# Will this change to a Trainium2 kernel pass its check?

The kernel runs 3 model parts in a row (gptneo, difft, gpt2xl) on the 8 cores of one Trainium2 chip. It is written with Tile and Bass and kept as a source tree under src/, which a build step joins into one file. The check builds it, runs it in the instruction-level simulator with the race detector on, and compares the outputs with a reference. The source before the change passes.

## The change

~~~diff
--- a/src/common/sems.py
+++ b/src/common/sems.py
@@ -6,7 +6,7 @@
     "at_pe", "at_v", "at_x",
     "ex_pe", "ex_v", "ex_a",
     "res", "res_pe", "fin",
-    "cut_pe", "cut_v", "cut_a", "tab_pe", "tab_v",
+    "cut_v", "tab_pe", "tab_v",
     "hc", "rt_v", "ds_pe", "ds_v", "ds_x", "ds_w", "dw_pe", "dw_v", "dm_a", "sg_a",
     "in_v", "in_a", "q_v", "xa_pe", "xa_v", "xa_a", "f_v", "f_a", "f_r",
     "tx0", "tx1", "txh0", "txh1", "txy", "txx",
--- a/src/difft/plan.py
+++ b/src/difft/plan.py
@@ -48,7 +48,8 @@
         *(Load("d_w" + n, getattr(m, "d_w" + n)[:], matrix(k, n), gate) for n in "qkv"), Load("d_wo", m.d_wo[:], matrix(k, "o", E), gate),
     ]
 def gate_loads(k, gate):
-    return [Load("d_gate", k.m.d_gate[:], matrix(k, "mgate"), gate), Load("d_up", k.m.d_up[:], matrix(k, "mup"), gate)]
-def down_load(k, gate):
-    return [Load("d_dn", k.m.d_dn[:], matrix(k, "mdown"), gate)]
+    return [Load("d_gate", k.m.d_gate[:], matrix(k, "mgate"), gate)]
+def ffn_loads(k, gate):
+    gate = [*gate, (k.s.ag_i1, 16)]
+    return [Load("d_up", k.m.d_up[:], matrix(k, "mup"), gate), Load("d_dn", k.m.d_dn[:], matrix(k, "mdown"), gate)]
 
--- a/src/difft/prep.py
+++ b/src/difft/prep.py
@@ -1,22 +1,23 @@
-from src.common.ctx import ACT, ALU, BF16
+from src.common.ctx import ACT, ALU, BF16, G
 from src.common.stream import landed
 from src.difft.config import CUT, E, MIX_GAIN, T
 from src.loads import J
 def cut(k, at, n):
-    m, s, dve = k.m, k.s, k.dve
+    m, s, dve, b = k.m, k.s, k.dve, n % G
     lam = m.lamc[:].rearrange("p (i j) -> p i j", j=2)
     dve.tensor_tensor(out=m.lamp[:], in0=lam[:, :, 0], in1=lam[:, :, 1], op=ALU.mult).then_inc(s.cut_v, 1)
     k.pe.wait_ge(s.cut_v, 1)
-    k.pe.matmul(k.bank[7][:, :2], m.ones[:E, :], m.lamp[:], start=True, stop=True).then_inc(s.cut_pe, 1)
-    k.act.wait_ge(s.cut_pe, 1)
-    k.act.activation(out=m.lame[:], in_=k.bank[7][:, :2], func=ACT.Exp).then_inc(s.cut_a, 1)
-    dve.wait_ge(s.cut_a, 1)
+    k.pe.wait_ge(s.gfree[b], n // G)
+    k.pe.matmul(k.bank[b][:, :2], m.ones[:E, :], m.lamp[:], start=True, stop=True).then_inc(s.gfull[b], 1)
+    k.act.wait_ge(s.gfull[b], n // G + 1)
+    k.act.activation(out=m.lame[:], in_=k.bank[b][:, :2], func=ACT.Exp).then_inc(s.gfree[b], 1)
+    dve.wait_ge(s.gfree[b], n // G + 1)
     dve.memset(m.cutv[:], 1.0).then_inc(s.cut_v, 1)
     dve.wait_ge(s.cut_v, 2)
     dve.scalar_tensor_tensor(
         out=m.cutv[:, 1:2], in0=m.lame[:, 1:2], scalar=-CUT, in1=m.lame[:, 0:1], op0=ALU.add, op1=ALU.subtract
     ).then_inc(s.cut_v, 1)
-    k.pe.wait_ge(s.cut_a, 1)
+    return n + 1
 def tables(k, at, n):
     m, s, pe, dve = k.m, k.s, k.pe, k.dve
     for name in ("cos0", "cos1", "sin0", "sin1"):
--- a/src/gpt2xl/plan.py
+++ b/src/gpt2xl/plan.py
@@ -11,12 +11,12 @@
             t[r, 2 * (A * r + i) + 1, i] = 1
         t[r, :, A] = r == 7
     return t.reshape(8 * 128, 8)
-def matrices(k, keys, qkv, out, up, down):
+def matrices(k, keys, qkv, out):
     arena.row(k, keys, ("x_k", [128, B * 2, 128], BF16))
     arena.row(k, qkv, ("x_wq", [P, C, COLS], BF16), ("x_wk", [P, C, COLS], BF16), ("x_wv", [P, C, COLS], BF16))
     arena.row(k, qkv, ("x_v", [128, B * 2, 128], BF16))
-    arena.row(k, up, ("x_up", [P, C, HID], BF16))
-    arena.row(k, down, ("x_dn", [128, M, D], BF16))
+    arena.row(k, keys, ("x_up", [P, C, HID], BF16))
+    arena.row(k, qkv, ("x_dn", [128, M, D], BF16))
     return arena.row(k, out, ("x_wo", [128, HP, D], BF16), ("yrow", [80, 2048], BF16))
 def work(k, at):
     at = arena.row(k, at, ("xo", [16, 1536], BF16))
@@ -57,9 +57,10 @@
     return cache(k, "k", k.m.x_k[:], gate)
 def value_load(k, gate):
     return cache(k, "v", k.m.x_v[:], gate)
-def up_load(k, gate):
-    return tall("x_up", k.m.x_up[:], rows(k, "up"), gate)
-def down_loads(k, gate):
+def up_load(k):
+    return tall("x_up", k.m.x_up[:], rows(k, "up"), [(k.s.xa_pe, 1)])
+def down_loads(k):
+    gate = [(k.s.xa_pe, 4)]
     down = k.ins["gpt2xl_w_down"]
     return [
         Load("x_dn", k.m.x_dn[:, : M - 1, :], down[: HID - LAST, :].rearrange("(c p) n -> p c n", p=128), gate),
--- a/src/gptneo/exchange.py
+++ b/src/gptneo/exchange.py
@@ -13,9 +13,10 @@
     m, s = k.m, k.s
     e, q = E[f"o{g}"], Q[f"o{g}"]
     x = m.res[:, :, tokens(g)]
+    if e == 0:
+        k.pe.wait_ge(s.res, 2)
+        k.dve.wait_ge(s.res, 2)
     ps = own.fold(k, e, (getattr(s, f"a2a_o{g}"), exchange.SENDERS), [m.recv[:, t, :] for t in GROUPS[g]], m.sel16, 128, C, A)
-    if e == 0:
-        k.dve.wait_ge(s.res, 2)
     own.add(k, e, x, ps, x)
     own.sums(k, e, q, x, 128, C, mean=True)
 def attn_norm(k, at, n, g, load):
--- a/src/layout.py
+++ b/src/layout.py
@@ -45,7 +45,7 @@
     qkv = dplan.attention(k, front)
     first = qkv + 24576
     ends = [dplan.first(k, first) - up, dplan.gates(k, up) - down, dplan.work(k, down) - end]
-    ends.append(xplan.matrices(k, front, qkv, first, up, gather) - up)
+    ends.append(xplan.matrices(k, front, qkv, first) - up)
     ends.append(xplan.work(k, down + 12800) - end)
     print("layout", end, k.nc.sbuf_usable_end - k.base - end, ends)
     assert max(ends) <= 0
--- a/src/schedule.py
+++ b/src/schedule.py
@@ -54,23 +54,25 @@
         if t == 2:
             for i in range(1, 7):
                 steps.insert(2 * i, (consts.vectors, i))
-            steps += [(consts.settle,), (dprep.cut,)]
+            steps.append((consts.settle,))
         if t == 3:
             steps.insert(3, (own_in.load, 0))
             steps.insert(8, (own_in.load, 1))
         steps = [s for s in steps if len(s) == 1 or s[0] is consts.vectors or 0 <= s[1] < neo.T]
+        if t == 3:
+            steps.insert(10, (exchange.attn_fold, 0))
         if t == 4:
-            steps.insert(0, (exchange.attn_fold, 0))
-            steps.insert(5, (exchange.attn_norm, 0, False))
+            steps = [
+                (qkv.queries, 4), (exchange.attn_norm, 0, False), (qkv.keys, 4), (attn.scores, 3), (qkv.values, 4), (attn.weights, 3), (attn.mix, 3), (oproj.tile, 3)
+            ]
         n = go(k, at, n, *steps)
     return n
 def feed(k, at, n):
     up, down = (lambda g, j: (ffn.up, g, j)), (lambda g, u: (ffn.down, g, u))
     n = go(
-        k, at, n, (attn.scores, 4), (attn.weights, 4), (attn.mix, 4), up(0, 0), (oproj.tile, 4), (load, dplan.attention_loads, ("o", 4)),
-        (load, xplan.qkv_loads, ("o", 4)), up(0, 1), up(0, 2), (exchange.attn_fold, 1), up(0, 3),
-        (exchange.attn_norm, 1, True), down(0, 0), down(0, 1), (exchange.attn_fold, 2), down(0, 2), down(0, 3), (exchange.attn_norm, 2, True),
-        *(down(0, u) for u in range(4, 8)),
+        k, at, n, (attn.scores, 4), (dprep.cut,), up(0, 0), (attn.weights, 4), up(0, 1), (attn.mix, 4), up(0, 2), (oproj.tile, 4),
+        (load, dplan.attention_loads, ("o", 4)), (load, xplan.qkv_loads, ("o", 4)), (exchange.attn_fold, 1), up(0, 3), (exchange.attn_norm, 1, True),
+        down(0, 0), down(0, 1), down(0, 2), (exchange.attn_fold, 2), down(0, 3), down(0, 4), (exchange.attn_norm, 2, True), *(down(0, u) for u in range(5, 8)),
     )
     n = go(
         k, at, n, *(up(1, j) for j in range(4)), (dex.enter_fold, 0), down(1, 0), (dex.enter_norm, 0, True), *(down(1, u) for u in range(1, 4)),
@@ -81,7 +83,7 @@
         k, at, n, (dqkv.heads, 0, q), (dqkv.heads, 0, kk), (dqkv.turn, 0, q), (dqkv.values, 0), (dqkv.turn, 0, kk), up(2, 0), (own.fetch,),
         (dattn.scores, 0), (dattn.weights, 0), up(2, 1), (dattn.turn, 0), up(2, 2), (own.fetch,), (dattn.mix, 0), up(2, 3),
         (load, dplan.gate_loads, ("up", 2)), (dattn.out, 0), down(2, 0), (doproj.tile, 0), (dex.enter_fold, 1), down(2, 1),
-        (dex.enter_norm, 1, True), down(2, 2), down(2, 3), (load, dplan.down_load, ("dn", 2)), (load, xplan.out_load, ("do", 0)),
+        (dex.enter_norm, 1, True), down(2, 2), down(2, 3), (load, dplan.ffn_loads, ("dn", 2)), (load, xplan.out_load, ("do", 0)),
     )
 def difft(k, at, n):
     q, kk = 0, 1
@@ -96,16 +98,13 @@
         k, at, n, (dqkv.heads, 2, q), (dqkv.heads, 2, kk), (dqkv.turn, 2, q), (dqkv.values, 2), (dqkv.turn, 2, kk), (dex.fold_out, 0), (xenter.send,),
         (dattn.scores, 3), (rows.publish, 0, k.m.y0T[:], E["d2"], k.y0s[:, :, :]), (dattn.weights, 3), (dattn.turn, 3), (dattn.mix, 3),
         (dex.attn_fold, 1), (dattn.out, 3), (doproj.tile, 3), (load, xplan.key_load, ("do", 3)), (dex.attn_norm, 1, False), (xenter.norm, False),
-        (xenter.pick,), (xqkv.project,), (load, xplan.value_load, ("xq",)), (dex.attn_fold, 2), (dex.attn_norm, 2, False),
-        *((xkeys.turn, u) for u in range(12)),
+        (xenter.pick,), (xqkv.project,), (load, xplan.value_load, ("xq",)), (dex.attn_fold, 2), (dex.attn_norm, 2, False), *(up(1, c) for c in range(4)),
     )
-    n = go(
-        k, at, n, up(1, 0), (xattn.scores,), up(1, 1), (xattn.softmax,), up(1, 2), up(1, 3), (xattn.mix,), down(1, 0), (xblocks.oproj,),
-        (rows.arrived, 0), down(1, 1), down(1, 2), (xex.attn_out,), *(down(1, u) for u in range(3, 6)), *(up(2, c) for c in range(4)),
-    )
-    end = [(k.s.gfree[at["gu", 2, 3] % G], at["gu", 2, 3] // G + 1)]
+    keys = lambda first: [(xkeys.turn, u) for u in range(first, first + 4)]
     return go(
-        k, at, n, (load, lambda k: xplan.up_load(k, end)), (dex.fold_out, 1), down(2, 0), down(2, 1), down(2, 2), (load, xplan.down_loads, ("gd", 2)),
+        k, at, n, *keys(0), down(1, 0), down(1, 1), *keys(4), down(1, 2), down(1, 3), *keys(8), down(1, 4), (xattn.scores,), (load, xplan.up_load),
+        down(1, 5), (xattn.softmax,), up(2, 0), up(2, 1), (own.fetch,), (xattn.mix,), (load, xplan.down_loads), up(2, 2), (xblocks.oproj,), up(2, 3),
+        (rows.arrived, 0), (dex.fold_out, 1), down(2, 0), (xex.attn_out,), down(2, 1), down(2, 2),
     )
 def gpt2xl(k, at, n):
     go(
~~~

## Review

The change moves x_up and x_dn onto the rows of keys and qkv, drops the cut_pe and cut_a semaphores, moves dprep.cut onto a rotating bank, and reorders the schedule. What does the placement in src/layout.py look like?

~~~text
$ cat -n src/layout.py | sed -n '1,80p'
1	from src.common import arena, consts, sems
2	from src.common.ctx import BF16, F32
3	from src.difft import config as dif
4	from src.difft import plan as dplan
5	from src.gpt2xl import config as xl
6	from src.gpt2xl import plan as xplan
7	from src.gptneo import config as neo
8	from src.gptneo import plan as nplan
9	def take(k):
10	    sems.take(k)
11	    place(k)
12	    arena.banks(k)
13	    consts.views(k)
14	def place(k):
15	    k.base = (k.nc.sbuf_usable_end - k.nc.sbuf_bytes_remaining + 31) // 32 * 32
16	    part = arena.row(
17	        k, 0,
18	        ("cb", [128, consts.COLS], BF16), ("ident", [128, 128], F32), ("hsel", [128, 2], F32), ("ones", [128, 128], F32), ("eps", [128, 1], F32),
19	        ("vc1", [128, neo.VECS], F32), ("vc2", [128, dif.VECS], F32), ("vc3", [xl.P, xl.VECS], F32), ("vc4", [128, xl.VECS4], F32), ("vc5", [xl.LAST, 1], F32),
20	        ("lamc", [dif.E, 4], F32), ("lamp", [dif.E, 2], F32), ("lame", [128, 2], F32), ("cutv", [128, 2], F32),
21	        ("x_core", [128, 8], F32), ("selown", [128, xl.A], BF16), ("x3", [128, xl.D], BF16),
22	        ("ex_sq", [128, 512], F32), ("ex_ta", [128, 512], F32), ("ex_st", [128, 64], F32), ("ex_mm", [128, 64], F32),
23	        ("ex_var", [128, 32], F32), ("ex_ln", [128, 32], F32), ("ex_rs", [128, 32], F32), ("hown0", [128, 512], BF16), ("hown1", [128, 512], BF16),
24	        ("res", [128, neo.C, neo.T * neo.A], F32), ("y0T", [128, neo.C, neo.T * neo.A], BF16),
25	    )
26	    recv = arena.row(k, part, ("part0", [128, 2, 2048], BF16), ("part1", [128, 2, 2048], BF16))
27	    arena.row(k, part, ("cst", [128, consts.COLS], F32), ("vrow0", [32, 128], BF16))
28	    arena.row(
29	        k, recv + 16384,
30	        ("vrow1", [neo.VECS - 32, 128], BF16), ("vrow2", [dif.VECS, 128], BF16), ("lamr", [4, dif.E], BF16),
31	        ("vrow3", [xl.VECS, xl.P], BF16), ("vrow4", [xl.VECS4, 128], BF16), ("vrow5", [1, xl.LAST], BF16),
32	    )
33	    gather = arena.row(k, recv, ("recv", [128, 5, 2048], BF16))
34	    arena.row(k, recv + 1024, ("d_recv", [128, 5, dif.D], BF16))
35	    arena.row(k, recv + 16384, ("x_recv", [xl.B, xl.D], BF16))
36	    front = arena.row(
37	        k, gather, ("hT0", [128, 8, 16, 32], BF16), ("hT1", [128, 8, 16, 32], BF16), ("hT2", [128, 8, 16, 16], BF16), ("hid", [128, 8, 2, 128], BF16)
38	    )
39	    arena.row(k, gather + 12288, ("xrow", [80, 2048], BF16))
40	    arena.row(k, gather + 4096, ("d_h0", [128, 8, 12, 16], BF16))
41	    arena.row(k, gather + 8192, ("d_h1", [128, 8, 12, 32], BF16))
42	    arena.row(k, gather + 16384, ("d_h2", [128, 8, 12, 16], BF16))
43	    up = nplan.front(k, front)
44	    down, end = nplan.ffn(k, up, up + 32768)
45	    qkv = dplan.attention(k, front)
46	    first = qkv + 24576
47	    ends = [dplan.first(k, first) - up, dplan.gates(k, up) - down, dplan.work(k, down) - end]
48	    ends.append(xplan.matrices(k, front, qkv, first, up, gather) - up)
49	    ends.append(xplan.work(k, down + 12800) - end)
50	    print("layout", end, k.nc.sbuf_usable_end - k.base - end, ends)
51	    assert max(ends) <= 0
~~~

The diff shows x_up moving onto x_k at front and x_dn moving onto x_wq and x_v at qkv; src/layout.py line 46 puts first, where x_wo lies, at qkv plus 24576. What are the constants in the config files and the group constant G?

~~~text
$ grep -rnE '^[A-Z][A-Za-z0-9_, ]* = ' src
src/gptneo/config.py:2:T, D, C = 5, 2048, 16
src/gptneo/config.py:3:H, E = 2, 128
src/gptneo/config.py:4:M = 8
src/gptneo/config.py:5:A = 16
src/gptneo/config.py:6:SCALE = 0.0884
src/gptneo/config.py:7:GROUPS = ((0, 1), (2, 3), (4,))
src/gptneo/config.py:8:GROUP_OF = (0, 0, 1, 1, 2)
src/gptneo/config.py:9:SHARDS = {
src/gptneo/config.py:13:G_A, B_A, B_O, G_M, B_M, B_DOWN, B_UP, VECS = 0, 16, 32, 48, 64, 80, 96, 104
src/gptneo/plan.py:6:VECTORS = ("g_a", "b_a", "b_o", "g_m", "b_m", "b_down", "b_up")
src/gptneo/ffn.py:8:UP = M // 2
src/sections.py:4:TOKENS = ((640, 2048), (512, 1536), (48, 1600))
src/common/ctx.py:3:BF16, F32 = mybir.dt.bfloat16, mybir.dt.float32
src/common/ctx.py:4:ACT = mybir.ActivationFunctionType
src/common/ctx.py:5:ALU = mybir.AluOpType
src/common/ctx.py:6:AX = mybir.AxisListType
src/common/ctx.py:7:ALL = ("core_a", "core_b", "hbm")
src/common/ctx.py:8:CORES = 8
src/common/ctx.py:9:G = 4
src/common/ctx.py:10:EPS = 1e-05
src/common/stream.py:1:RING = 12
src/common/consts.py:6:NEG = -1e30
src/common/consts.py:7:IDENT, MASK_D, MASK_F, SEL16, ROT, SELX, SEL6, SUM, HSEL, COLS = 0, 128, 256, 384, 400, 496, 544, 552, 808, 810
src/common/own.py:2:PE, DVE, NORM = 2, 10, 3
src/common/own.py:3:TABLE = "natural_log_exp_and_others"
src/common/exchange.py:1:SENDERS, READ = 16, 16
src/common/sems.py:3:LOCAL = (
src/common/sems.py:15:REMOTE = (
src/order.py:1:ROWS = ("o0", "o1", "o2", "d0", "d1", "p0", "d2", "e0", "p1", "p2", "x0", "e1", "e2", "x1")
src/order.py:2:E = {name: i for i, name in enumerate(ROWS)}
src/order.py:3:Q = {name: i for i, name in enumerate(r for r in ROWS if r[0] != "e" and r != "x1")}
src/difft/config.py:2:T, D, C = 4, 1536, 12
src/difft/config.py:3:H, E, V = 2, 96, 192
src/difft/config.py:4:M = 4
src/difft/config.py:5:A = 16
src/difft/config.py:6:SCALE = 0.102062073
src/difft/config.py:7:GROUPS = ((0,), (1, 2), (3,))
src/difft/config.py:8:GROUP_OF = (0, 1, 1, 2)
src/difft/config.py:9:MIX_GAIN, CUT = 0.4, 0.6
src/difft/config.py:10:SHARDS = {
(62 lines in all)
~~~

What is the schedule before the change?

~~~text
$ cat -n src/schedule.py | sed -n '1,80p'
1	from src import layout, sections
2	from src.common import consts, own, rows, stream
3	from src.common.ctx import G
4	from src.difft import attn as dattn
5	from src.difft import exchange as dex
6	from src.difft import ffn as dffn
7	from src.difft import oproj as doproj
8	from src.difft import plan as dplan
9	from src.difft import prep as dprep
10	from src.difft import qkv as dqkv
11	from src.gpt2xl import attn as xattn
12	from src.gpt2xl import blocks as xblocks
13	from src.gpt2xl import enter as xenter
14	from src.gpt2xl import exchange as xex
15	from src.gpt2xl import keys as xkeys
16	from src.gpt2xl import plan as xplan
17	from src.gpt2xl import qkv as xqkv
18	from src.gptneo import attn, exchange, ffn, norm_in, oproj, own_in, plan, qkv
19	from src.gptneo import config as neo
20	from src.loads import J
21	from src.order import E
22	def run(k):
23	    layout.take(k)
24	    with sections.section(k):
25	        at = {}
26	        n = front(k, at)
27	        n = feed(k, at, n)
28	        n = difft(k, at, n)
29	        gpt2xl(k, at, n)
30	        sections.finish(k)
31	    sections.store(k)
32	def go(k, at, n, *steps):
33	    for step, *args in steps:
34	        after = step(k, at, n, *args)
35	        n = n if after is None else after
36	    return n
37	def load(k, at, n, make, *slots):
38	    stream.issue(k, J, make(k, *([(k.s.gfull[at[j] % G], at[j] // G + 1)] for j in slots)))
39	def front(k, at):
40	    first, rest = plan.loads(k, consts.loads(k))
41	    stream.issue(k, J, first)
42	    k.pid = k.sp.partition_id()
43	    stream.issue(k, J, rest(dplan.small(k) + xplan.small(k)))
44	    k.act.preload_act_table_set(own.TABLE)
45	    consts.fill(k)
46	    n = go(k, at, 0, (norm_in.stats, 0))
47	    consts.build(k)
48	    n = go(k, at, n, (norm_in.scale, 0), (norm_in.turn, 0, 0), (norm_in.turn, 0, 1))
49	    for t in range(neo.T):
50	        steps = [
51	            (norm_in.stats, t + 1), (qkv.queries, t), (attn.scores, t - 1), (norm_in.scale, t + 1), (qkv.keys, t), (norm_in.turn, t + 1, 0),
52	            (attn.weights, t - 1), (qkv.values, t), (attn.mix, t - 1), (norm_in.turn, t + 1, 1), (oproj.tile, t - 1),
53	        ]
54	        if t == 2:
55	            for i in range(1, 7):
56	                steps.insert(2 * i, (consts.vectors, i))
57	            steps += [(consts.settle,), (dprep.cut,)]
58	        if t == 3:
59	            steps.insert(3, (own_in.load, 0))
60	            steps.insert(8, (own_in.load, 1))
61	        steps = [s for s in steps if len(s) == 1 or s[0] is consts.vectors or 0 <= s[1] < neo.T]
62	        if t == 4:
63	            steps.insert(0, (exchange.attn_fold, 0))
64	            steps.insert(5, (exchange.attn_norm, 0, False))
65	        n = go(k, at, n, *steps)
66	    return n
67	def feed(k, at, n):
68	    up, down = (lambda g, j: (ffn.up, g, j)), (lambda g, u: (ffn.down, g, u))
69	    n = go(
70	        k, at, n, (attn.scores, 4), (attn.weights, 4), (attn.mix, 4), up(0, 0), (oproj.tile, 4), (load, dplan.attention_loads, ("o", 4)),
71	        (load, xplan.qkv_loads, ("o", 4)), up(0, 1), up(0, 2), (exchange.attn_fold, 1), up(0, 3),
72	        (exchange.attn_norm, 1, True), down(0, 0), down(0, 1), (exchange.attn_fold, 2), down(0, 2), down(0, 3), (exchange.attn_norm, 2, True),
73	        *(down(0, u) for u in range(4, 8)),
74	    )
75	    n = go(
76	        k, at, n, *(up(1, j) for j in range(4)), (dex.enter_fold, 0), down(1, 0), (dex.enter_norm, 0, True), *(down(1, u) for u in range(1, 4)),
77	        (dprep.tables,), *(down(1, u) for u in range(4, 8)),
78	    )
79	    q, kk = 0, 1
80	    return go(
~~~

What steps follow line 80, including the gpt2xl phase?

~~~text
$ cat -n src/schedule.py | sed -n '80,140p'
80	    return go(
81	        k, at, n, (dqkv.heads, 0, q), (dqkv.heads, 0, kk), (dqkv.turn, 0, q), (dqkv.values, 0), (dqkv.turn, 0, kk), up(2, 0), (own.fetch,),
82	        (dattn.scores, 0), (dattn.weights, 0), up(2, 1), (dattn.turn, 0), up(2, 2), (own.fetch,), (dattn.mix, 0), up(2, 3),
83	        (load, dplan.gate_loads, ("up", 2)), (dattn.out, 0), down(2, 0), (doproj.tile, 0), (dex.enter_fold, 1), down(2, 1),
84	        (dex.enter_norm, 1, True), down(2, 2), down(2, 3), (load, dplan.down_load, ("dn", 2)), (load, xplan.out_load, ("do", 0)),
85	    )
86	def difft(k, at, n):
87	    q, kk = 0, 1
88	    up, down = (lambda g, c: (dffn.up, g, c)), (lambda g, u: (dffn.down, g, u))
89	    n = go(
90	        k, at, n, (dex.attn_fold, 0), (dex.attn_norm, 0, True), (dqkv.heads, 1, q), (dqkv.heads, 1, kk), (dqkv.turn, 1, q), (dex.enter_fold, 2),
91	        (dqkv.values, 1), (dqkv.turn, 1, kk), (dex.enter_norm, 2, False), (dattn.scores, 1), up(0, 0), (dattn.weights, 1), (dattn.turn, 1),
92	        (own.fetch,), (dattn.scores, 2), up(0, 1), (own.fetch,), (dattn.mix, 1), (dattn.weights, 2), up(0, 2), (dattn.out, 1), (doproj.tile, 1),
93	        (dattn.turn, 2), up(0, 3), (own.fetch,), (dattn.mix, 2), down(0, 0), down(0, 1), down(0, 2), (dattn.out, 2), (doproj.tile, 2),
94	    )
95	    n = go(
96	        k, at, n, (dqkv.heads, 2, q), (dqkv.heads, 2, kk), (dqkv.turn, 2, q), (dqkv.values, 2), (dqkv.turn, 2, kk), (dex.fold_out, 0), (xenter.send,),
97	        (dattn.scores, 3), (rows.publish, 0, k.m.y0T[:], E["d2"], k.y0s[:, :, :]), (dattn.weights, 3), (dattn.turn, 3), (dattn.mix, 3),
98	        (dex.attn_fold, 1), (dattn.out, 3), (doproj.tile, 3), (load, xplan.key_load, ("do", 3)), (dex.attn_norm, 1, False), (xenter.norm, False),
99	        (xenter.pick,), (xqkv.project,), (load, xplan.value_load, ("xq",)), (dex.attn_fold, 2), (dex.attn_norm, 2, False),
100	        *((xkeys.turn, u) for u in range(12)),
101	    )
102	    n = go(
103	        k, at, n, up(1, 0), (xattn.scores,), up(1, 1), (xattn.softmax,), up(1, 2), up(1, 3), (xattn.mix,), down(1, 0), (xblocks.oproj,),
104	        (rows.arrived, 0), down(1, 1), down(1, 2), (xex.attn_out,), *(down(1, u) for u in range(3, 6)), *(up(2, c) for c in range(4)),
105	    )
106	    end = [(k.s.gfree[at["gu", 2, 3] % G], at["gu", 2, 3] // G + 1)]
107	    return go(
108	        k, at, n, (load, lambda k: xplan.up_load(k, end)), (dex.fold_out, 1), down(2, 0), down(2, 1), down(2, 2), (load, xplan.down_loads, ("gd", 2)),
109	    )
110	def gpt2xl(k, at, n):
111	    go(
112	        k, at, n, (xblocks.up,), (dex.fold_out, 2), (rows.publish, 1, k.m.y1T[:], E["e2"], k.y1s[:, :, :]), (xblocks.down,), (rows.arrived, 1),
113	        (xex.fold_out,), (rows.publish, 2, k.m.y2T[:], E["x1"], k.y2s[:, :, :]), (rows.arrived, 2),
114	    )
~~~

Several hazards are on the list: x_up over x_k, x_dn over x_v, the cut bank, and the res wait ahead of the fold. What do own.fold, own.add and own.sums wait for and increment?

~~~text
$ cat -n src/common/own.py | sed -n '1,80p'
1	from src.common.ctx import ACT, ALU, AX
2	PE, DVE, NORM = 2, 10, 3
3	TABLE = "natural_log_exp_and_others"
4	def fetch(k, at, n):
5	    k.act.preload_act_table_set(TABLE)
6	def buffer(k, q):
7	    h, sent = ((k.m.hown0, k.s.txh0), (k.m.hown1, k.s.txh1))[q % 2]
8	    if q >= 2:
9	        k.dve.wait_ge(sent, 16 * (q // 2))
10	    return h, sent
11	def fold(k, e, rx, parts, sel, p, chunks, a, alone=False):
12	    pe, s = k.pe, k.s
13	    pe.wait_ge(*rx)
14	    if e:
15	        pe.wait_ge(s.ex_v, DVE * e - 3)
16	    n = len(parts)
17	    out = k.bank[7][:p, : chunks * n * a].rearrange("p (c t) -> p c t", c=chunks)
18	    for t, rows in enumerate(parts):
19	        for c in range(chunks):
20	            last = pe.matmul(out[:, c, t * a : t * a + a], rows[:, c * p : c * p + p], sel, start=True, stop=True)
21	    last.then_inc(s.ex_pe, PE if alone else 1)
22	    return out
23	def add(k, e, out, psum, res, alone=False):
24	    k.dve.wait_ge(k.s.ex_pe, PE * e + 1)
25	    k.dve.tensor_tensor(out=out, in0=res, in1=psum, op=ALU.add).then_inc(k.s.ex_v, DVE if alone else 1)
26	def sums(k, e, q, x, p, chunks, mean):
27	    s, act, dve, m = k.s, k.act, k.dve, k.m
28	    n = x.shape[2]
29	    sq = m.ex_sq[:p, : chunks * n].rearrange("p (c t) -> p c t", c=chunks)
30	    act.wait_ge(s.ex_v, DVE * e + 1)
31	    act.activation(out=sq, in_=x, func=ACT.Square).then_inc(s.ex_a, 1)
32	    dve.wait_ge(s.ex_v, DVE * e + 1)
33	    if mean:
34	        dve.tensor_reduce(out=m.ex_st[:p, :n], in_=x.rearrange("p c t -> p t c"), axis=AX.X, op=ALU.add)
35	    dve.wait_ge(s.ex_a, NORM * q + 1)
36	    dve.tensor_reduce(out=m.ex_st[:p, n : 2 * n], in_=sq.rearrange("p c t -> p t c"), axis=AX.X, op=ALU.add).then_inc(s.ex_v, 1)
37	def rstd(k, e, q, n, p, width, mean, load):
38	    s, act, dve, pe, m = k.s, k.act, k.dve, k.pe, k.m
39	    pe.wait_ge(s.ex_v, DVE * e + 2)
40	    lo = 0 if mean else n
41	    pe.matmul(k.bank[7][:p, lo : 2 * n], m.ones[:p, :p], m.ex_st[:p, lo : 2 * n], start=True, stop=True).then_inc(s.ex_pe, 1)
42	    if load:
43	        act.preload_act_table_set(TABLE)
44	    if mean:
45	        dve.wait_ge(s.ex_pe, PE * e + 2)
46	        dve.tensor_scalar(out=m.ex_mm[:p, : 2 * n], in0=k.bank[7][:p, : 2 * n], scalar1=1.0 / width, scalar2=None, op0=ALU.mult).then_inc(s.ex_v, 1)
47	        dve.wait_ge(s.ex_v, DVE * e + 3)
48	        dve.tensor_tensor(out=m.ex_var[:p, :n], in0=m.ex_mm[:p, :n], in1=m.ex_mm[:p, :n], op=ALU.mult).then_inc(s.ex_v, 1)
49	        dve.wait_ge(s.ex_v, DVE * e + 4)
50	        dve.tensor_tensor(out=m.ex_var[:p, :n], in0=m.ex_mm[:p, n : 2 * n], in1=m.ex_var[:p, :n], op=ALU.subtract).then_inc(s.ex_v, 1)
51	        act.wait_ge(s.ex_v, DVE * e + 5)
52	        src, scale = m.ex_var[:p, :n], 1.0
53	    else:
54	        act.wait_ge(s.ex_pe, PE * e + 2)
55	        src, scale = k.bank[7][:p, n : 2 * n], 1.0 / width
56	    act.activation(out=m.ex_ln[:p, :n], in_=src, func=ACT.Ln, scale=scale, bias=m.eps[:p, 0:1]).then_inc(s.ex_a, 1)
57	    act.wait_ge(s.ex_a, NORM * q + 2)
58	    act.activation(out=m.ex_rs[:p, :n], in_=m.ex_ln[:p, :n], func=ACT.Exp, scale=-0.5).then_inc(s.ex_a, 1)
59	def apply(k, e, q, h, x, p, chunks, gain, bias=None, mean=False):
60	    s, dve, m = k.s, k.dve, k.m
61	    n = x.shape[2]
62	    shape = [p, chunks, n]
63	    over_c = lambda ap: ap.unsqueeze(1).to_broadcast(shape)
64	    over_t = lambda ap: ap.unsqueeze(2).to_broadcast(shape)
65	    ta = m.ex_ta[:p, : chunks * n].rearrange("p (c t) -> p c t", c=chunks)
66	    tb = m.ex_sq[:p, : chunks * n].rearrange("p (c t) -> p c t", c=chunks)
67	    if mean:
68	        dve.tensor_tensor(out=ta, in0=x, in1=over_c(m.ex_mm[:p, :n]), op=ALU.subtract).then_inc(s.ex_v, 1)
69	        dve.wait_ge(s.ex_v, DVE * e + 6)
70	        dve.wait_ge(s.ex_a, NORM * q + 3)
71	        dve.tensor_tensor(out=tb, in0=ta, in1=over_c(m.ex_rs[:p, :n]), op=ALU.mult).then_inc(s.ex_v, 1)
72	        dve.wait_ge(s.ex_v, DVE * e + 7)
73	        dve.tensor_tensor(out=ta, in0=tb, in1=over_t(gain), op=ALU.mult).then_inc(s.ex_v, 1)
74	        dve.wait_ge(s.ex_v, DVE * e + 8)
75	        dve.tensor_tensor(out=h, in0=ta, in1=over_t(bias), op=ALU.add).then_inc(s.ex_v, 2)
76	    else:
77	        dve.wait_ge(s.ex_a, NORM * q + 3)
78	        dve.tensor_tensor(out=ta, in0=x, in1=over_c(m.ex_rs[:p, :n]), op=ALU.mult).then_inc(s.ex_v, 5)
79	        dve.wait_ge(s.ex_v, DVE * e + 7)
80	        dve.tensor_tensor(out=h, in0=ta, in1=over_t(gain), op=ALU.mult).then_inc(s.ex_v, 3)
~~~

Which semaphores do xattn scores, softmax and mix increment, in particular xa_pe, and which tiles do they read?

~~~text
$ cat -n src/gpt2xl/attn.py | sed -n '1,80p'
1	from src.common.ctx import ACT, ALU, AX, BF16, G
2	from src.common.stream import landed
3	from src.gpt2xl.config import B, E, H, HP, S, SCALE
4	from src.gpt2xl.keys import SLOTS
5	from src.loads import J
6	def heads(k, h):
7	    return k.act.copy if h < 2 else k.dve.tensor_copy
8	def scores(k, at, n):
9	    m, s, pe, dve = k.m, k.s, k.pe, k.dve
10	    dve.wait_ge(s.in_v, 6)
11	    dve.memset(m.ptd[:], 0.0).then_inc(s.xa_v, 1)
12	    pe.wait_ge(s.q_v, 6)
13	    for u in (at["keys", SLOTS - 2], at["keys", SLOTS - 1]):
14	        pe.wait_ge(s.gfree[u % G], u // G + 1)
15	    for sp in range(2):
16	        for b in range(B):
17	            last = pe.matmul(k.bank[4 + sp][:, b * 8 : b * 8 + 8], m.x_k[:, b * 2 + sp, :], m.qd[:, b, :, :], start=True, stop=True)
18	    last.then_inc(s.xa_pe, 1)
19	    for eng in (k.act, dve):
20	        eng.wait_ge(s.xa_pe, 1)
21	    for h in range(H):
22	        q = slice(32 * h, 32 * h + 32)
23	        for sp in range(2):
24	            src = k.bank[4 + sp][q, : B * 8].rearrange("p (b h u) -> p h u b", h=H, u=2)[:, h]
25	            last = heads(k, h)(out=m.x_s[q, 2 * sp : 2 * sp + 2, :], in_=src)
26	        if h % 2:
27	            last.then_inc((s.xa_a, s.xa_v)[h // 2], 1)
28	    pe.wait_ge(s.xa_v, 2)
29	    pe.wait_ge(s.xa_a, 1)
30	    for u in range(4):
31	        pe.transpose(k.bank[6][:B, u * S : u * S + S], m.x_s[:, u, :], m.ident[:])
32	    for hp in range(HP):
33	        last = pe.matmul(k.bank[4][:B, hp * 2 : hp * 2 + 2], m.kd[:, hp, :], m.hsel[:], start=True, stop=True)
34	    last.then_inc(s.xa_pe, 1)
35	def softmax(k, at, n):
36	    m, s, act, dve = k.m, k.s, k.act, k.dve
37	    past = k.bank[6][:B, :].rearrange("b (u h t) -> b h u t", u=4, h=H)
38	    me = k.bank[4][:B, :H]
39	    dve.wait_ge(s.xa_pe, 2)
40	    dve.tensor_reduce(out=m.x_mx[:], in_=past, axis=AX.XY, op=ALU.max).then_inc(s.xa_v, 1)
41	    dve.wait_ge(s.xa_v, 3)
42	    dve.tensor_tensor(out=m.x_m2[:], in0=m.x_mx[:], in1=me, op=ALU.max).then_inc(s.xa_v, 1)
43	    dve.wait_ge(s.xa_v, 4)
44	    dve.tensor_scalar(out=m.x_nm[:], in0=m.x_m2[:], scalar1=-SCALE, scalar2=None, op0=ALU.mult).then_inc(s.xa_v, 1)
45	    dve.wait_ge(s.xa_v, 5)
46	    dve.scalar_tensor_tensor(out=m.x_t[:], in0=me, scalar=SCALE, in1=m.x_nm[:], op0=ALU.mult, op1=ALU.add).then_inc(s.xa_v, 1)
47	    act.wait_ge(s.xa_v, 5)
48	    for h in range(H):
49	        last = act.activation(
50	            out=m.x_p[:, :, h, :], in_=past[:, h], func=ACT.Exp, scale=SCALE, bias=m.x_nm[:, h : h + 1], accum_out=m.x_r[:, h : h + 1]
51	        )
52	    last.then_inc(s.xa_a, 1)
53	    act.wait_ge(s.xa_v, 6)
54	    act.activation(out=m.x_es[:], in_=m.x_t[:], func=ACT.Exp).then_inc(s.xa_a, 1)
55	    dve.wait_ge(s.xa_a, 3)
56	    dve.tensor_tensor(out=m.x_den[:], in0=m.x_r[:], in1=m.x_es[:], op=ALU.add).then_inc(s.xa_v, 1)
57	    dve.wait_ge(s.xa_v, 7)
58	    dve.reciprocal(out=m.x_ri[:], in_=m.x_den[:]).then_inc(s.xa_v, 1)
59	    dve.wait_ge(s.xa_v, 8)
60	    ri = m.x_ri[:].unsqueeze(1).unsqueeze(3).to_broadcast([B, 4, H, 32])
61	    dve.tensor_tensor(out=m.x_p[:], in0=m.x_p[:], in1=ri, op=ALU.mult).then_inc(s.xa_v, 1)
62	    dve.tensor_tensor(out=m.x_psf[:], in0=m.x_es[:], in1=m.x_ri[:], op=ALU.mult).then_inc(s.xa_v, 1)
63	    dve.wait_ge(s.xa_v, 10)
64	    dve.tensor_copy(out=m.x_psx[:], in_=m.x_psf[:].unsqueeze(2).to_broadcast([B, H, E])).then_inc(s.xa_v, 1)
65	def mix(k, at, n):
66	    m, s, pe, act, dve = k.m, k.s, k.pe, k.act, k.dve
67	    pT = k.bank[5][:].bitcast(BF16)
68	    pe.wait_ge(s.xa_v, 9)
69	    for u in range(4):
70	        pe.transpose(pT[:, u * B : u * B + B], m.x_p[:, u].rearrange("b h t -> b (h t)"), m.identb[:B, :B])
71	    pe.wait_ge(s.xa_v, 11)
72	    for hp in range(HP):
73	        last = pe.transpose(pT[:, (4 + hp) * B : (5 + hp) * B], m.x_psx[:, 2 * hp : 2 * hp + 2, :].rearrange("b h e -> b (h e)"), m.identb[:B, :B])
74	    last.then_inc(s.xa_pe, 1)
75	    for eng in (act, dve):
76	        eng.wait_ge(s.xa_pe, 3)
77	    for h in range(H):
78	        q = slice(32 * h, 32 * h + 32)
79	        last = heads(k, h)(out=m.ptd[q, :, :, h].rearrange("p b u -> p u b"), in_=pT[q, : 4 * B].rearrange("p (u b) -> p u b", u=4))
80	        if h % 2:
~~~

src/gpt2xl/attn.py lines 17 and 18 make xa_pe 1 follow the reads of x_k there. Which xa_pe increments stand at lines 85 to 103, and does the fourth follow the last reads of x_v?

~~~text
$ cat -n src/gpt2xl/attn.py | sed -n '80,110p'
80	        if h % 2:
81	            last.then_inc((s.xa_a, s.xa_v)[h // 2], 1)
82	    dve.wait_ge(s.xa_a, 4)
83	    dve.tensor_tensor(
84	        out=m.x_tv[:], in0=pT[:, 4 * B : 6 * B], in1=m.x_qkv[:, 2 * HP :, :].rearrange("p g b -> p (g b)"), op=ALU.mult
85	    ).then_inc(s.xa_v, 1)
86	    landed(pe, k, J["x_v"])
87	    pe.wait_ge(s.xa_a, 4)
88	    pe.wait_ge(s.xa_v, 12)
89	    for b in range(B):
90	        for sp in range(2):
91	            rhs = m.ptd[:, b, 2 * sp : 2 * sp + 2, :]
92	            last = pe.matmul(k.bank[4][:, b * 8 : b * 8 + 8], m.x_v[:, b * 2 + sp, :], rhs, start=sp == 0, stop=sp == 1)
93	    last.then_inc(s.xa_pe, 1)
94	    for half, (eng, copy, sem) in enumerate(((act, act.copy, s.xa_a), (dve, dve.tensor_copy, s.xa_v))):
95	        q = slice(E * half, E * half + E)
96	        eng.wait_ge(s.xa_pe, 4)
97	        copy(out=m.x_x[q, :, :], in_=k.bank[4][q, : B * 8].rearrange("p (b u h) -> p u h b", u=2, h=H)[:, half]).then_inc(sem, 1)
98	    pe.wait_ge(s.xa_a, 5)
99	    pe.wait_ge(s.xa_v, 14)
100	    for half in range(2):
101	        last = pe.matmul(k.bank[6][:, : HP * B], m.sumsel[half], m.x_x[:, half::2, :], start=half == 0, stop=half == 1)
102	    last.then_inc(s.xa_pe, 1)
103	    dve.wait_ge(s.xa_pe, 5)
104	    dve.tensor_tensor(out=m.x_mix[:].rearrange("p g b -> p (g b)"), in0=k.bank[6][:, : HP * B], in1=m.x_tv[:], op=ALU.add).then_inc(s.xa_v, 1)
105	    dve.wait_ge(s.xa_v, 15)
106	    dve.tensor_scalar(
107	        out=m.x_mix[E:, HP - 1, :], in0=m.x_mix[E:, HP - 1, :], scalar1=m.x_core[E:, 6:7], scalar2=None, op0=ALU.mult
108	    ).then_inc(s.xa_v, 1)
~~~

xa_pe 4 at line 93 follows the x_v reads. The changed schedule puts dex.fold_out 1 before xex.attn_out, while ROWS in src/order.py has x0 before e1: which row index does dex.fold_out pass to own.fold?

~~~text
$ cat -n src/difft/exchange.py | sed -n '1,60p'
1	from src.common import exchange, own, rows
2	from src.difft.config import A, C, D, G_A, G_M, GROUPS
3	from src.gptneo import out as neo_out
4	from src.order import E, Q
5	def tokens(g):
6	    return slice((GROUPS[g][0] + 1) * A, (GROUPS[g][-1] + 2) * A)
7	def hT(k, g):
8	    return (k.m.d_h0, k.m.d_h1, k.m.d_h2)[g][:]
9	def recv(k, g):
10	    return [k.m.d_recv[:, i + 1, :] for i in GROUPS[g]]
11	def send(k, g, x, n, rx):
12	    rows.complete(k.pool, k, n)
13	    src, read = exchange.buffer(k, x)
14	    t0, nt = GROUPS[g][0] + 1, len(GROUPS[g])
15	    exchange.scatter_rows(k, src[:, :nt, :D], k.m.d_recv[:, t0 : t0 + nt, :], rx, read, A)
16	def normed(k, g, name, x, gain, rx, load):
17	    e, q, w = E[name], Q[name], x.shape[2]
18	    own.rstd(k, e, q, w, 128, D, False, load)
19	    h, sent = own.buffer(k, q)
20	    own.apply(k, e, q, h[:, : C * w].rearrange("p (c t) -> p c t", c=C), x, 128, C, k.m.vc2[:, gain : gain + C])
21	    k.pool.wait_ge(k.s.ex_v, own.DVE * (e + 1))
22	    exchange.gather(k, h[:, : C * w], hT(k, g).rearrange("p r c t -> p r (c t)"), rx, sent)
23	def enter_fold(k, at, n, g):
24	    neo_out.fold(k, g)
25	    own.sums(k, E[f"d{g}"], Q[f"d{g}"], k.m.y0T[:, :C, tokens(g)], 128, C, mean=False)
26	def enter_norm(k, at, n, g, load):
27	    normed(k, g, f"d{g}", k.m.y0T[:, :C, tokens(g)], G_A, getattr(k.s, f"ag_i{g}"), load)
28	def attn_fold(k, at, n, g):
29	    m, s = k.m, k.s
30	    e, tok = E[f"p{g}"], tokens(g)
31	    x = m.res[:, :C, tok]
32	    ps = own.fold(k, e, (getattr(s, f"a2a_p{g}"), exchange.SENDERS), recv(k, g), m.sel16, 128, C, A)
33	    own.add(k, e, x, ps, m.y0T[:, :C, tok])
34	    own.sums(k, e, Q[f"p{g}"], x, 128, C, mean=False)
35	def attn_norm(k, at, n, g, load):
36	    normed(k, g, f"p{g}", k.m.res[:, :C, tokens(g)], G_M, getattr(k.s, f"ag_f{g}"), load)
37	def fold_out(k, at, n, g):
38	    m, s = k.m, k.s
39	    e = E[f"e{g}"]
40	    t0, t1 = GROUPS[g][0] * A, (GROUPS[g][-1] + 1) * A
41	    ps = own.fold(k, e, (getattr(s, f"a2a_e{g}"), exchange.SENDERS), recv(k, g), m.sel16, 128, C, A, alone=True)
42	    own.add(k, e, m.y1T[:, :, t0:t1], ps, m.res[:, :C, tokens(g)], alone=True)
~~~

dex.fold_out uses E e1, and own.fold waits on ex_v. Which row index and waits does xex.attn_out pass to own.fold, and how does it increment ex_v?

~~~text
$ cat -n src/gpt2xl/exchange.py | sed -n '1,50p'
1	from src.common import exchange, own
2	from src.common.ctx import ALU
3	from src.gpt2xl.config import A, B_DOWN, B_M, C, D, G_M, P
4	from src.order import E, Q
5	def attn_out(k, at, n):
6	    m, s = k.m, k.s
7	    e, q, x = E["x0"], Q["x0"], m.x_own[:]
8	    ps = own.fold(k, e, (s.a2a_x0, exchange.SENDERS), [m.x_recv[:]], m.sel6, P, C, A)
9	    own.add(k, e, x, ps, x)
10	    own.sums(k, e, q, x, P, C, mean=True)
11	    own.rstd(k, e, q, A, P, D, True, False)
12	    h, sent = own.buffer(k, q)
13	    own.apply(k, e, q, h[:P, : C * A].rearrange("p (c t) -> p c t", c=C), x, P, C, m.vc3[:, G_M : G_M + C], m.vc3[:, B_M : B_M + C], mean=True)
14	    bias = m.vc3[:, B_DOWN : B_DOWN + C].unsqueeze(2).to_broadcast([P, C, A])
15	    k.dve.tensor_tensor(out=x, in0=x, in1=bias, op=ALU.add).then_inc(s.f_r, 1)
16	    k.pool.wait_ge(s.ex_v, own.DVE * (e + 1))
17	    exchange.gather(k, h[:P, : C * A], m.x_h2[:].rearrange("p r c t -> p r (c t)"), s.ag_g, sent)
18	def fold_out(k, at, n):
19	    m, s = k.m, k.s
20	    e = E["x1"]
21	    ps = own.fold(k, e, (s.a2a_x1, exchange.SENDERS), [m.x_recv[:]], m.sel6, P, C, A, alone=True)
22	    k.dve.wait_ge(s.f_r, 1)
23	    own.add(k, e, m.y2T[:], ps, m.x_own[:], alone=True)
~~~

attn_out uses E x0. What does the section that wraps the schedule look like?

~~~text
$ cat -n src/sections.py | sed -n '1,70p'
1	from concourse import mybir
2	from src.common import arena
3	from src.common.ctx import BF16
4	TOKENS = ((640, 2048), (512, 1536), (48, 1600))
5	def section(k):
6	    s = k.s
7	    k.y0s, k.y1s, k.y2s = (k.nc.dram_tensor(f"y{i}s", [8, rows // 8, width], BF16) for i, (rows, width) in enumerate(TOKENS))
8	    done = {(y, 1): [t[:, :, :]] for y, t in ((s.y0, k.y0s), (s.y1, k.y1s), (s.y2, k.y2s))}
9	    done[s.fin, 4] = arena.everything(k)
10	    return k.tc.tile_critical(name="layers", done=done)
11	def finish(k):
12	    s = k.s
13	    for sem, uses in ((s.tx0, 7), (s.tx1, 7), (s.txh0, 5), (s.txh1, 5), (s.txy, 3), (s.txx, 1)):
14	        k.pool.wait_ge(sem, 16 * uses)
15	    for eng in (k.pe, k.act, k.dve, k.pool):
16	        eng.nop().then_inc(s.fin, 1)
17	def store(k):
18	    o, sp = k.outs, k.sp
19	    with k.tc.manual_schedule(engines={mybir.EngineType.SP}):
20	        _stores(k, o, sp)
21	def _stores(k, o, sp):
22	    for out, src, tiles in ((o[0], k.y0s, 5), (o[1], k.y1s, 4)):
23	        for t in range(tiles):
24	            rows = out[t * 128 : t * 128 + 128, :].rearrange("(s a) d -> s a d", s=8)
25	            sp.dma_start(out=rows, in_=src[:, t * 16 : t * 16 + 16, :], max_dma_last_dim=2048)
26	    sp.dma_start(out=o[2].rearrange("(s a) d -> s a d", s=8), in_=k.y2s[:, :, :])
~~~

Placement is still open: whether x_dn from qkv reaches x_wo. What are HID, M, LAST, B, C and D in the gpt2xl config?

~~~text
$ grep -rnE = src/gpt2xl/config.py
2:B, D, P, C = 48, 1600, 100, 16
3:H, E, HP = 4, 64, 2
4:COLS, STEP = H * E, 3 * E
5:S = 128
6:HID, M = 800, 7
7:LAST = HID - 128 * (M - 1)
8:A = 6
9:SCALE = 0.125
10:BLOCK = 400
11:SHARDS = {"gpt2xl_w_up": (None, ALL), "gpt2xl_b_up": (ALL,), "gpt2xl_w_down": (ALL, None)}
12:G_A, B_A, B_O, G_M, B_M, B_DOWN, VECS = 0, 16, 32, 48, 64, 80, 96
13:B_QKV, B_UP, VECS4 = 0, 6, 12
~~~

x_dn is 7*1600*2 = 22400 bytes, under the 24576 before x_wo. Do the docs keep the instructions of PE in program order, so that PE cannot pass the blocked fold?

~~~text
$ grep -rnE 'def tile_critical|program order|in.order' docs
(library or docs, not printed)
~~~

Line 210 of docs/trainium-docs/memories/02-psum.md says of TensorE that its MATMULs begin and end in program order, with a reserve about estimated end times for matmuls on different tiles, and that an LDWEIGHTS may overlap matmuls still in flight; tile_critical itself was not read. src/order.py line 1 gives p2 index 9, x0 index 10, e1 index 11, and src/common/own.py line 15 makes row e1 wait for 10*11-3 = 107. Rows 0 to 9 give 10*10 = 100. Does the run stop there?

## Verdict

1. The change moves x_up, x_dn, cut, the d_up load and the first fold, and puts dex.fold_out 1 before xex.attn_out.
2. x_up takes 16*800*2 = 25600 bytes at front; its gate xa_pe 1 follows the x_k reads (src/gpt2xl/attn.py 13 to 18). x_dn takes 22400 bytes at qkv, below x_wo at plus 24576; xa_pe 4 follows the x_v reads (line 93).
3. The res wait now precedes the fold on PE; both own_in.load steps stand earlier in the schedule, likely harmless. cut pairs gfull and gfree on bank n % G. The ag_i1 gate follows dex.enter_norm 1 in the schedule, so SP likely proceeds.
4. Heaviest risk: src/order.py line 1 puts x0 (10) before e1 (11). own.fold (own.py 14 and 15) makes PE wait for ex_v at DVE*e-3. Before, schedule.py ran attn_out (line 104) ahead of fold_out 1 (line 108), so x0 raised ex_v first.
5. Now fold_out 1 uses e = 11 (src/difft/exchange.py 39 to 41) and waits for 107. Rows 0 to 9 give 100. The rest comes from x0, whose fold (src/gpt2xl/exchange.py 8) stands behind that wait on PE. DVE waits for ex_pe from it (own.py 24). Matmuls on PE start in program order, so the wait is never met: deadlock.
6. Still open: whether tile_critical keeps issue order, and the remaining gptneo reorder.

Forecast: deadlock.

## The check

~~~text
tile_stack_gptneo_difft_gpt2xl.py: 40 modules, 1718 lines
E   concourse.bass_interp.DeadlockException: Deadlock detected!
Core 6 deadlocked waiting for Sem109 (ex_v), sem=100 is_ge 110 in I-4545
Core 6 deadlocked waiting for Sem175 (gfull2), sem=39 is_ge 40 in I-4495
Core 6 deadlocked waiting for Sem108 (ex_pe), sem=20 is_ge 23 in I-4485
Core 6 deadlocked waiting for Sem143 (y1), sem=0 is_ge 1 in I-4853
Core 6 deadlocked waiting for Sem109 (ex_v), sem=100 is_ge 107 in I-4461
(cores stuck: [0, 1, 2, 3, 4, 5, 6, 7]; every core's waits and its program are in check.log)
1 failed
~~~

## Finding the cause

The run stopped with ex_v at 100 of 107 in I-4461, the wait of own.fold for row e1, and ex_pe at 20 of 23. How do the lines of the changed schedule around dex.fold_out 1 and xex.attn_out stand in src/schedule.py now?

~~~text
$ cat -n src/schedule.py | sed -n '88,114p'
88	def difft(k, at, n):
89	    q, kk = 0, 1
90	    up, down = (lambda g, c: (dffn.up, g, c)), (lambda g, u: (dffn.down, g, u))
91	    n = go(
92	        k, at, n, (dex.attn_fold, 0), (dex.attn_norm, 0, True), (dqkv.heads, 1, q), (dqkv.heads, 1, kk), (dqkv.turn, 1, q), (dex.enter_fold, 2),
93	        (dqkv.values, 1), (dqkv.turn, 1, kk), (dex.enter_norm, 2, False), (dattn.scores, 1), up(0, 0), (dattn.weights, 1), (dattn.turn, 1),
94	        (own.fetch,), (dattn.scores, 2), up(0, 1), (own.fetch,), (dattn.mix, 1), (dattn.weights, 2), up(0, 2), (dattn.out, 1), (doproj.tile, 1),
95	        (dattn.turn, 2), up(0, 3), (own.fetch,), (dattn.mix, 2), down(0, 0), down(0, 1), down(0, 2), (dattn.out, 2), (doproj.tile, 2),
96	    )
97	    n = go(
98	        k, at, n, (dqkv.heads, 2, q), (dqkv.heads, 2, kk), (dqkv.turn, 2, q), (dqkv.values, 2), (dqkv.turn, 2, kk), (dex.fold_out, 0), (xenter.send,),
99	        (dattn.scores, 3), (rows.publish, 0, k.m.y0T[:], E["d2"], k.y0s[:, :, :]), (dattn.weights, 3), (dattn.turn, 3), (dattn.mix, 3),
100	        (dex.attn_fold, 1), (dattn.out, 3), (doproj.tile, 3), (load, xplan.key_load, ("do", 3)), (dex.attn_norm, 1, False), (xenter.norm, False),
101	        (xenter.pick,), (xqkv.project,), (load, xplan.value_load, ("xq",)), (dex.attn_fold, 2), (dex.attn_norm, 2, False), *(up(1, c) for c in range(4)),
102	    )
103	    keys = lambda first: [(xkeys.turn, u) for u in range(first, first + 4)]
104	    return go(
105	        k, at, n, *keys(0), down(1, 0), down(1, 1), *keys(4), down(1, 2), down(1, 3), *keys(8), down(1, 4), (xattn.scores,), (load, xplan.up_load),
106	        down(1, 5), (xattn.softmax,), up(2, 0), up(2, 1), (own.fetch,), (xattn.mix,), (load, xplan.down_loads), up(2, 2), (xblocks.oproj,), up(2, 3),
107	        (rows.arrived, 0), (dex.fold_out, 1), down(2, 0), (xex.attn_out,), down(2, 1), down(2, 2),
108	    )
109	def gpt2xl(k, at, n):
110	    go(
111	        k, at, n, (xblocks.up,), (dex.fold_out, 2), (rows.publish, 1, k.m.y1T[:], E["e2"], k.y1s[:, :, :]), (xblocks.down,), (rows.arrived, 1),
112	        (xex.fold_out,), (rows.publish, 2, k.m.y2T[:], E["x1"], k.y2s[:, :, :]), (rows.arrived, 2),
113	    )
~~~

Which waits of the stuck cores does check.log name?

~~~text
$ grep -rnE 'Core 0.*waiting|Core 0 deadlocked|I-4461' check.log
22: Core 6 deadlocked waiting for Sem109 (ex_v), sem=100 is_ge 107 in instruction I-4461
447: Core 3 deadlocked waiting for Sem109 (ex_v), sem=100 is_ge 107 in instruction I-4461
466: Core 4 deadlocked waiting for Sem109 (ex_v), sem=100 is_ge 107 in instruction I-4461
503: Core 7 deadlocked waiting for Sem109 (ex_v), sem=100 is_ge 107 in instruction I-4461
1086: Core 2 deadlocked waiting for Sem109 (ex_v), sem=100 is_ge 107 in instruction I-4461
1182: Core 5 deadlocked waiting for Sem109 (ex_v), sem=100 is_ge 107 in instruction I-4461
1384: I-4736:  PE Matmult out=[dt.float32@bank0_set:[[512, 48], [1, 400]]] in=[dt.bfloat16@timed_kernel/x_dn_218_set+4800:[[11200, 128], [1, 400]], dt.bfloat16@timed_kernel/x_hid_251_set+144:[[336, 128], [1, 48]]] start_tensor_calc=False stop_tensor_calc=False tile_size=(128, 64) tile_position=(0, 0)  l [WORKER 1] Core
1385: Core 0 deadlocked waiting for Sem109 (ex_v), sem=100 is_ge 110 in instruction I-4545
1386: Core 0 deadlocked waiting for Sem109 (ex_v), sem=100 is_ge 107 in instruction I-4461
1387: Core 0 deadlocked waiting for Sem175 (gfull2), sem=39 is_ge 40 in instruction I-4495
1388: Core 0 deadlocked waiting for Sem108 (ex_pe), sem=20 is_ge 23 in instruction I-4485
1389: Core 0 deadlocked waiting for Sem143 (y1), sem=0 is_ge 1 in instruction I-4853
1971: Core 1 deadlocked waiting for Sem109 (ex_v), sem=100 is_ge 107 in instruction I-4461
~~~

Core 0 in check.log waits for ex_v 107 at 100 in I-4461 and for ex_pe 23 at 20 in I-4485. src/schedule.py line 107 has dex.fold_out 1 ahead of xex.attn_out. Does the order x0 before e1, as in src/order.py, let the run finish?

The message names I-4461, waiting for ex_v 107 while it holds 100, and I-4485, waiting for ex_pe 23 at 20; it names no engine, but own.fold puts the first wait on PE and own.add the second on DVE. Line 15 of src/common/own.py makes the fold of row e wait for DVE*e-3; e1 is index 11 in src/order.py, so 10*11-3 = 107, and own.add waits for PE*e+1 = 2*11+1 = 23. Rows 0 to 9 have given 10*10 = 100. The missing counts come from row x0, index 10, whose fold in xex.attn_out is queued on PE behind this wait. The change set it off in src/schedule.py line 107: (dex.fold_out, 1) now precedes (xex.attn_out,), where the old schedule ran attn_out first. The matmuls on PE start in their order, so neither wait can be met.

~~~diff
--- a/src/schedule.py
+++ b/src/schedule.py
@@ -104,7 +104,7 @@
     return go(
         k, at, n, *keys(0), down(1, 0), down(1, 1), *keys(4), down(1, 2), down(1, 3), *keys(8), down(1, 4), (xattn.scores,), (load, xplan.up_load),
         down(1, 5), (xattn.softmax,), up(2, 0), up(2, 1), (own.fetch,), (xattn.mix,), (load, xplan.down_loads), up(2, 2), (xblocks.oproj,), up(2, 3),
-        (rows.arrived, 0), (dex.fold_out, 1), down(2, 0), (xex.attn_out,), down(2, 1), down(2, 2),
+        (rows.arrived, 0), down(2, 0), (xex.attn_out,), down(2, 1), (dex.fold_out, 1), down(2, 2),
     )
 def gpt2xl(k, at, n):
     go(
~~~

The kernel likely passes: row x0 brings ex_v to 110 before the fold of e1 needs 107, and ex_pe reaches 22 before that fold adds to it. The moved loads and tiles stay as the change set them. A remaining ordering fault elsewhere is less likely but not excluded.

~~~text
tile_stack_gptneo_difft_gpt2xl.py: 40 modules, 1718 lines
Relative error of output 0 in the simulator: 4.188e-03
Relative error of output 1 in the simulator: 6.013e-03
Relative error of output 2 in the simulator: 7.322e-03
1 passed
~~~

## Why

The changed src/schedule.py put dex.fold_out 1, the fold of row e1, ahead of xex.attn_out, which holds the fold of row x0. src/order.py gives x0 index 10 and e1 index 11, and own.fold in src/common/own.py makes PE wait for ex_v at 10*11-3 = 107 before the fold of e1. The run hung with ex_v at 100 in I-4461; the missing counts had to come from row x0, whose fold was issued on PE behind that wait. With fold_out 1 behind attn_out the kernel passed; the patch also moved fold_out 1 behind down(2, 0) and down(2, 1), so the runs do not isolate the swap. In these runs the fold of e1 ahead of that of x0 hung, while x0 before e1, as in ROWS, held.

Read before the verdict: src/layout.py:1-80, src/schedule.py:1-80, src/schedule.py:80-140, src/common/own.py:1-80, src/gpt2xl/attn.py:1-80, src/gpt2xl/attn.py:80-110, src/difft/exchange.py:1-60, src/gpt2xl/exchange.py:1-50, src/sections.py:1-70.
